# Will this change to a Trainium2 kernel pass its check?

The kernel runs 3 model parts in a row (wan, longf, mobilellm) on the 8 cores of one Trainium2 chip. It is written with Tile and Bass and kept as a source tree under src/, which a build step joins into one file. The check builds it, runs it in the instruction-level simulator with the race detector on, and compares the outputs with a reference. The source before the change passes.

## The change

~~~diff
--- a/src/wan/layer.py
+++ b/src/wan/layer.py
@@ -22,10 +22,11 @@
     k.tc.no_sync_barrier()
     norm1.modulate(k, hT, shift, scale)
     cos, sin = begin.angles(k, wide)
-    memT, ssq = memory.turn(k, k.stream["w_mem"].at(0, 0, D)), k.tile("w_ssq", [1, 640], F32)
+    ssq = k.tile("w_ssq", [1, 640], F32)
     enter("w_kv")
     k.tc.no_sync_barrier()
     kr = kvq.keys(k, hT, cos, sin, ssq)
+    memT = memory.turn(k, k.stream["w_mem"].at(0, 0, D))
     mem_keys = memory.keys(k, memT, ssq)
     sums = kvq.sum_keys(k, ssq)
     k.tc.no_sync_barrier()
--- a/src/wan/plan.py
+++ b/src/wan/plan.py
@@ -24,7 +24,7 @@
         Need("w_mod_all", 4 * 768, "w_start", "w_attn"),
         Need("w_mod01", 96, "w_start", "w_norm"),
         Need("w_gain", 4 * 12, "w_start", "w_q"),
-        Need("w_memT", 2 * D, "w_mem", "w_attn"),
+        Need("w_memT", 2 * D, "w_kv", "w_attn"),
         Need("w_mem_k", 4 * 384, "w_mem", "w_out"),
         Need("w_mem_sq", 2 * 384, "w_mem", "w_kv"),
         Need("w_ssq", 4 * 640, "w_mem", "w_q"),
@@ -83,7 +83,7 @@
     group = lambda name, last: Weight("w_w_" + name, D, [(0, 384, "w_mem")], last, source(name))
     return [Weight("w_w_mod01", D, [(0, 384, "w_start")], "w_norm", source("mod", 384, 0)),
             *(Weight(f"w_x{d}", 128, [(0, D, "w_start")], "w_kv", source("x", d)) for d in range(4)),
-            group("k", "w_kv"), Weight("w_mem", 128, [(0, D, "w_mem")], "w_norm", source("mem"))] + [
+            group("k", "w_kv"), Weight("w_mem", 128, [(0, D, "w_mem")], "w_kv", source("mem"))] + [
             group(n, "w_attn" if n == "cv" else "w_kv") for n in ("ck", "q", "v", "cv")] + [
             Weight("w_w_mod25", D, [(0, 768, "w_norm")], "w_attn", source("mod", 768, 3072)),
             Weight("w_w_o", D, even(D, ["w_norm"] * 4), "w_out", source("o", "rows"), 3),
~~~

## Review

The change moves memory.turn behind kvq.keys in src/wan/layer.py and alters two lifetimes in src/wan/plan.py. What does layer.py do around the moved call, and in which order are the phases entered?

~~~text
$ cat -n src/wan/layer.py | sed -n '1,75p'
1	from src.common.kernel import ALU, F32
2	from src.wan import attn_out, begin, cross, ffn, kvq, memory, modulation, norm1
3	from src.wan.attention import SelfAttention
4	from src.wan.config import D
5	def project(k, enter):
6	    act = modulation.silu(k)
7	    k.tc.no_sync_barrier()
8	    enter("w_start")
9	    raw = begin.load_angles(k)
10	    enter("w_mem")
11	    early = modulation.Slice(k, act, "w_w_mod01", 384)
12	    early.part(0, 0, 12)
13	    sent = early.send()
14	    rows = begin.early_vectors(k)
15	    x = [k.stream[f"w_x{d}"].at(0, 0, D) for d in range(4)]
16	    z = norm1.normalize(k, x)
17	    wide = begin.expand(k, raw)
18	    hT = norm1.turn(k, z)
19	    k.tc.no_sync_barrier()
20	    enter("w_norm")
21	    shift, scale = modulation.first(k, sent)
22	    k.tc.no_sync_barrier()
23	    norm1.modulate(k, hT, shift, scale)
24	    cos, sin = begin.angles(k, wide)
25	    memT, ssq = memory.turn(k, k.stream["w_mem"].at(0, 0, D)), k.tile("w_ssq", [1, 640], F32)
26	    enter("w_kv")
27	    k.tc.no_sync_barrier()
28	    kr = kvq.keys(k, hT, cos, sin, ssq)
29	    mem_keys = memory.keys(k, memT, ssq)
30	    sums = kvq.sum_keys(k, ssq)
31	    k.tc.no_sync_barrier()
32	    got = {}
33	    def finish_keys():
34	        k.tc.no_sync_barrier()
35	        got["rk"] = kvq.norms(k, sums)
36	        got["keys"] = kvq.swap_keys(k, kr, got["rk"])
37	        k.tc.no_sync_barrier()
38	    q, query_sums = kvq.queries(k, hT, cos, sin, finish_keys)
39	    k.tc.no_sync_barrier()
40	    values, xT = kvq.values(k, hT, rows), norm1.own(k, x)
41	    rq = kvq.query_scales(k, query_sums)
42	    v_theirs, arrived = kvq.swap_values(k, values)
43	    attention = SelfAttention(k, q, rq, got["keys"], (values, v_theirs))
44	    mem_values = memory.Values(k, memT, rows)
45	    share = lambda: memory.share(k, mem_keys, mem_values.pay, got["rk"][:, 512:640])
46	    return attention, arrived, xT, modulation.Slice(k, act, "w_w_mod25", 768), mem_values, share
47	def run(k, enter, later):
48	    attention, arrived, xT, late, mem_values, share = project(k, enter)
49	    enter("w_q", arrived)
50	    begin.late_vectors(k)
51	    enter("w_attn", arrived)
52	    got = {}
53	    def spare(i):
54	        if i < 8:
55	            late.part(i // 4 * 384, i % 4 * 3, 3)
56	        else:
57	            mem_values.part(i % 4 * 3, 3)
58	        if i == 7:
59	            got["rows"] = late.send()
60	    attention.run({i: lambda i=i: spare(i) for i in range(12)})
61	    arrived = attention.arrived
62	    passes = attn_out.Passes(k, k.stream["w_w_o"])
63	    mem = share()
64	    passes.add(attention.all[0], 0)
65	    k.tc.no_sync_barrier()
66	    k.columns.turn(k, "w_vec1")
67	    gate, shift2, scale2, gate2 = modulation.rest(k, got["rows"])
68	    for name, g in (("b_o", gate), ("b_down", gate2)):
69	        k.nc.vector.tensor_tensor(k.columns[name], k.columns[name], g, ALU.mult)
70	    x = attn_out.with_bias(k, "w_x_o", xT, "b_o")
71	    k.tc.no_sync_barrier()
72	    passes.add(attention.all[1], 1)
73	    passes.add(attention.all[2], 2, last=True)
74	    enter("w_out", arrived)
75	    k.tc.no_sync_barrier()
~~~

layer.py enters w_start, w_mem, w_norm, w_kv, w_q, w_attn, w_out in that order, and the changed line puts the turn after enter("w_kv") and kvq.keys. Which tiles does plan.py place, and with what lifetimes?

~~~text
$ cat -n src/wan/plan.py | sed -n '1,80p'
1	from concourse import bass
2	from src.common.arena import Need
3	from src.common.attend import unit_needs
4	from src.common.norm import norm_needs
5	from src.common.stream import Weight, even, plain
6	from src.wan.config import D, K, UNITS
7	def needs():
8	    n = [
9	        Need("w_vec0_rows", 256, "w_start", "w_mem"),
10	        Need("w_vec0", 4 * 93, "w_start", "w_cq"),
11	        Need("w_cond_rows", 256, "w_start", "w_start"),
12	        Need("w_rows", 2 * 384, "w_start", "w_attn"),
13	        Need("w_z", 8 * D, "w_start", "w_norm"),
14	        Need("row_stats", 4 * 128, "w_start", "w_norm"),
15	        *(Need(f"row{i}_{what}", 32, "w_start", "w_norm") for i in (0, 2) for what in ("mean_var", "rstd")),
16	        *(Need(f"row_low{d}", 32, "w_start", "w_norm") for d in range(2)),
17	        Need("w_cosn", 512, "w_start", "w_norm"),
18	        Need("w_sinn", 512, "w_start", "w_norm"),
19	        Need("w_wide_angles", 2048, "w_start", "w_norm"),
20	        Need("w_cos", 1024, "w_start", "w_q"),
21	        Need("w_sin", 1024, "w_start", "w_q"),
22	        Need("w_silu", 24, "w_start", "w_attn"),
23	        Need("w_mod_row", 4 * 768, "w_start", "w_attn"),
24	        Need("w_mod_all", 4 * 768, "w_start", "w_attn"),
25	        Need("w_mod01", 96, "w_start", "w_norm"),
26	        Need("w_gain", 4 * 12, "w_start", "w_q"),
27	        Need("w_memT", 2 * D, "w_mem", "w_attn"),
28	        Need("w_mem_k", 4 * 384, "w_mem", "w_out"),
29	        Need("w_mem_sq", 2 * 384, "w_mem", "w_kv"),
30	        Need("w_ssq", 4 * 640, "w_mem", "w_q"),
31	        Need("w_hT", 2 * K * 512, "w_norm", "w_q"),
32	        Need("w_xT", 2 * D, "w_kv", "w_out"),
33	        Need("w_kg", 2048, "w_kv", "w_q"),
34	        Need("w_sq", 2048, "w_kv", "w_q"),
35	        Need("w_t1", 2048, "w_kv", "w_q"),
36	        Need("w_t2", 2048, "w_kv", "w_q"),
37	        Need("w_kr", 3072, "w_kv", "w_kv"),
38	        Need("w_ssq_all", 4 * 640, "w_kv", "w_kv"),
39	        Need("w_ssq_q", 2048, "w_kv", "w_attn"),
40	        Need("w_ssq_q_all", 2048, "w_kv", "w_q"),
41	        Need("w_rq", 32, "w_kv", "w_out"),
42	        Need("w_rk", 4 * 640, "w_kv", "w_out"),
43	        Need("w_k_mine", 3072, "w_kv", "w_attn"),
44	        Need("w_k_theirs", 3072, "w_kv", "w_attn"),
45	        Need("w_v_mine", 3072, "w_kv", "w_attn"),
46	        Need("w_v_theirs", 3072, "w_kv", "w_attn"),
47	        Need("w_vec1_rows", 256, "w_q", "w_out"),
48	        Need("w_vec1", 4 * 72, "w_q", "l_qkv"),
49	        Need("w_q", 3072, "w_kv", "w_attn"),
50	        Need("w_mod25", 192, "w_attn", "l_attn"),
51	        Need("w_mem_pay", 1536, "w_attn", "w_cross"),
52	        Need("w_mem_kv", 8 * 1536, "w_attn", "w_cross"),
53	        Need("w_pT", 2 * 8192, "w_attn", "w_attn"),
54	        Need("w_mix", 3072, "w_attn", "w_out"),
55	        *(Need(f"w_mix_all{i}", 1024, "w_attn", "w_out") for i in range(3)),
56	        Need("w_x_o", 4 * D, "w_attn", "w_out"),
57	        Need("w_x1", 4 * D, "w_out", "w_cq"),
58	        Need("w_x1b", 2 * D, "w_out", "w_cq"),
59	        Need("w_x_co", 4 * D, "w_cq", "w_co"),
60	        Need("w_q2", 2 * D, "w_cq", "w_cross"),
61	        Need("w_q2_sq", 2 * D, "w_cq", "w_cross"),
62	        Need("w_rq2", 32, "w_cq", "w_cross"),
63	        Need("w_p2T", 2 * 2048, "w_cross", "w_cross"),
64	        Need("w_mix2", 2 * D, "w_cross", "w_co"),
65	        Need("w_x2", 4 * D, "w_co", "w_up"),
66	        Need("w_x2b", 2 * D, "w_co", "w_norm2"),
67	        *(Need(f"w_h2_{i}", 1024, "w_norm2", "w_up") for i in range(3)),
68	        Need("w_h2_both", 4 * D, "w_norm2", "w_up"),
69	        Need("w_x_down", 4 * D, "w_up", "l_attn"),
70	        Need("w_hid", 2 * UNITS * 256, "w_up", "l_qkv"),
71	        *(Need(f"w_part{i}", 1536, "w_down", "l_attn") for i in range(2)),
72	        *(Need(f"w_part_in{i}", 1536, "w_down", "l_attn") for i in range(2)),
73	        Need("w_ff", 4 * D, "w_down", "l_attn"),
74	        Need("w_y", D, "w_down", "l_attn"),
75	        Need("w_yT", 2 * D, "w_down", "m_out"),
76	        Need("w_yn", 2 * D, "l_attn", "m_end"),
77	    ]
78	    n += unit_needs("w_s", 2048, "w_attn", "w_attn", Need) + unit_needs("w_s2", 2048, "w_cross", "w_cross", Need)
79	    n += norm_needs("w_n2", K, 128, "w_norm2", "w_norm2", Need)
80	    return n + [x for w in weights(None) for x in w.needs()]
~~~

Which weights follow in plan.py?

~~~text
$ cat -n src/wan/plan.py | sed -n '80,140p'
80	    return n + [x for w in weights(None) for x in w.needs()]
81	def weights(k):
82	    source = _sources(k) if k else lambda name, *how: None
83	    group = lambda name, last: Weight("w_w_" + name, D, [(0, 384, "w_mem")], last, source(name))
84	    return [Weight("w_w_mod01", D, [(0, 384, "w_start")], "w_norm", source("mod", 384, 0)),
85	            *(Weight(f"w_x{d}", 128, [(0, D, "w_start")], "w_kv", source("x", d)) for d in range(4)),
86	            group("k", "w_kv"), Weight("w_mem", 128, [(0, D, "w_mem")], "w_norm", source("mem"))] + [
87	            group(n, "w_attn" if n == "cv" else "w_kv") for n in ("ck", "q", "v", "cv")] + [
88	            Weight("w_w_mod25", D, [(0, 768, "w_norm")], "w_attn", source("mod", 768, 3072)),
89	            Weight("w_w_o", D, even(D, ["w_norm"] * 4), "w_out", source("o", "rows"), 3),
90	            Weight("w_w_cq", D, even(D, ["w_kv", "w_kv", "w_attn", "w_attn"]), "w_cq", source("cq", "columns")),
91	            Weight("w_w_co", D, even(D, ["w_attn", "w_attn", "w_out", "w_out"]), "w_co", source("co", "rows"), 3),
92	            Weight("w_w_up", D, [(0, 640, "w_out"), (640, 640, "w_out"), (1280, 960, "w_cq")], "w_up", source("up")),
93	            Weight("w_w_down", 2240, even(D, ["w_cq", "w_cq", "w_up", "w_up"]), "l_qkv", source("down"))]
94	def _sources(k):
95	    ins, sync, rank = k.ins, k.nc.sync, k.rank
96	    r = rank.on(sync)
97	    peer = [rank.peer(sync, e) for e in range(4)]
98	    def source(name, how=None, base=0):
99	        if name in ("x", "mem"):
100	            ap = ins["wan_" + name]
101	            return (lambda j, n, lo, width: ap[bass.ds(peer[how] * 128, 128), :]) if name == "x" else plain(ap)
102	        ap = ins["wan_w_" + name]
103	        if name == "mod":
104	            return lambda j, n, lo, width: ap[j * 128:(j + n) * 128, bass.ds(r * how + base, how)]
105	        if how == "rows":
106	            return lambda j, n, lo, width: ap[bass.ds(peer[j // 3] * 384 + j % 3 * 128, n * 128), lo:lo + width]
107	        if how == "columns":
108	            return lambda j, n, lo, width: ap[j * 128:(j + n) * 128, bass.ds(peer[lo // 384] * 384, width)]
109	        return plain(ap)
110	    return source
~~~

memory.turn is the moved routine, named in layer.py line 25. Which PSUM tiles and SBUF tiles does it use?

~~~text
$ cat -n src/wan/memory.py | sed -n '1,80p'
1	from src.common import evacuate
2	from src.common.exchange import everyone
3	from src.common.kernel import ACT, ALU, F32, P
4	from src.common.matmul import accumulate, flip
5	from src.wan.config import K
6	def turn(k, mem):
7	    memT = k.tile("w_memT", [P, K, 128])
8	    for lo in (0, 8):
9	        n = min(8, K - lo)
10	        turned = k.banks.flip()
11	        for i in range(n):
12	            flip(k, turned[:, i * 128:i * 128 + 128], mem[:, (lo + i) * 128:(lo + i) * 128 + 128])
13	        evacuate.copy(k, memT[:, lo:lo + n, :], turned[:, 0:n * 128].rearrange("p (n t) -> p n t", n=n))
14	    return memT
15	def keys(k, memT, ssq):
16	    nc, cols, w = k.nc, k.columns, k.stream["w_w_ck"]
17	    gain, out, sq = k.tile("w_gain", [P, 3], F32), k.tile("w_mem_k", [P, 3, 128], F32), k.tile("w_mem_sq", [P, 3, 128])
18	    nc.vector.tensor_tensor(gain[:], cols["g_ckn"], cols["g_cqn"], ALU.mult)
19	    acc = k.banks.mm()
20	    for i in range(3):
21	        accumulate(k, acc[:, i * 128:i * 128 + 128], [(w.at(j, i * 128, 128), memT[:, j, :]) for j in range(K)])
22	    for i in range(3):
23	        part, bias = acc[:, i * 128:i * 128 + 128], cols.one("b_ck", i)
24	        nc.scalar.activation(sq[:, i, :], part, ACT.Square, bias=bias)
25	        nc.vector.tensor_scalar(out[:, i, :], part, bias, gain[:, i:i + 1], ALU.add, ALU.mult)
26	    sums = k.banks.flip(F32)
27	    accumulate(k, sums[0:1, 0:128], [(k.consts.ones[:, 0:1], sq[:, i, :]) for i in range(3)])
28	    nc.vector.tensor_copy(ssq[:, 512:640], sums[0:1, 0:128])
29	    return out
30	class Values:
31	    def __init__(self, k, memT, rows):
32	        self.k, self.memT, self.rows, self.acc = k, memT, rows, None
33	    def part(self, first, n):
34	        k = self.k
35	        if first == 0:
36	            self.acc, self.pay = k.banks.mm(), k.tile("w_mem_pay", [P, 768])
37	        out = self.acc[:, 0:384]
38	        for j in range(first, first + n):
39	            k.nc.tensor.matmul(out, lhsT=self.memT[:, j, :], rhs=k.stream["w_w_cv"].at(j, 0, 384), start=j == 0, stop=False)
40	        if first + n == K:
41	            k.nc.tensor.matmul(out, lhsT=k.consts.ones[32:33, :], rhs=self.rows[32:33, :], start=False, stop=True)
42	            k.nc.scalar.copy(self.pay[:, 384:768], out)
43	def share(k, keys, pay, rk):
44	    k.nc.vector.tensor_tensor(pay[:, 0:384].rearrange("p (i t) -> p i t", i=3), keys[:], rk.unsqueeze(1).to_broadcast([P, 3, 128]), ALU.mult)
45	    out = k.tile("w_mem_kv", [P, 8, 768])
46	    everyone(k, out, pay)
47	    return out
~~~

kvq.keys now runs before the turn, by the changed layer.py. What does keys use?

~~~text
$ cat -n src/wan/kvq.py | sed -n '1,80p'
1	from src.common import evacuate
2	from src.common.exchange import ACROSS, Send, exchange
3	from src.common.kernel import ACT, ALU, F32, P
4	from src.common.matmul import accumulate
5	from src.common.norm import root_inverse
6	from src.wan.config import D, EPS, K, LOG_SCALE
7	def turned(k, name, hT, cos, sin, bias, gain, sums):
8	    nc, w, cols = k.nc, k.stream["w_w_" + name], k.columns
9	    for i in range(3):
10	        acc = k.banks.mm()
11	        accumulate(k, acc[:], [(w.at(j, i * 128, 128), hT[:, j, :]) for j in range(K)])
12	        kg, sq = k.tile("w_kg", [P, 512], bufs=2), k.tile("w_sq", [P, 512], bufs=2)
13	        nc.vector.tensor_scalar(kg[:], acc[:], cols.one(bias, i), cols.one(gain, i), ALU.add, ALU.mult)
14	        nc.scalar.activation(sq[:], acc[:], ACT.Square, bias=cols.one(bias, i))
15	        nc.tensor.matmul(sums, lhsT=k.consts.ones[:, 0:1], rhs=sq[:], start=i == 0, stop=i == 2)
16	        rot = k.banks.flip(F32)
17	        nc.tensor.matmul(rot[:], lhsT=k.consts.turn_pairs, rhs=kg[:], start=True, stop=True)
18	        t1, t2 = k.tile("w_t1", [P, 512], bufs=2), k.tile("w_t2", [P, 512], bufs=2)
19	        nc.vector.tensor_tensor(t1[:], kg[:], cos[:], ALU.mult)
20	        nc.vector.tensor_tensor(t2[:], rot[:], sin[:], ALU.mult)
21	        yield i, t1, t2
22	def sum_group(k, out, src, tiles):
23	    width = src.shape[-1]
24	    sends = []
25	    for e in range(4):
26	        moves = [(out[e:e + 1, j * 128:j * 128 + 128], src[0:1, (j ^ e) * 128:(j ^ e) * 128 + 128]) for j in range(tiles)]
27	        if width > tiles * 128:
28	            moves.append((out[e:e + 1, tiles * 128:width], src[0:1, tiles * 128:width]))
29	        sends.append(Send(e, 0xF << 4 * e, *moves))
30	    return exchange(k, [out[:]], sends)
31	def keys(k, hT, cos, sin, ssq):
32	    kr, sums = k.tile("w_kr", [P, 3, 512]), k.banks.wide()
33	    for i, t1, t2 in turned(k, "k", hT, cos, sin, "b_k", "g_kn", sums[0:1, 0:512]):
34	        k.nc.vector.tensor_tensor(kr[:, i, :], t1[:], t2[:], ALU.add)
35	    k.nc.vector.tensor_copy(ssq[:, 0:512], sums[0:1, 0:512])
36	    return kr
37	def sum_keys(k, ssq):
38	    rows = k.tile("w_ssq_all", [4, 640], F32)
39	    sum_group(k, rows, ssq, 4)
40	    return rows
41	def norms(k, rows):
42	    rk, acc = k.tile("w_rk", [P, 640], F32), k.banks.wide()
43	    for lo, n in ((0, 512), (512, 128)):
44	        accumulate(k, acc[:, lo:lo + n], [(k.consts.ones32[0:4, :], rows[:, lo:lo + n])])
45	    root_inverse(k, rk[:], acc[:, 0:640], EPS, 1.0 / D)
46	    return rk
47	def values(k, hT, rows):
48	    mine = k.tile("w_v_mine", [P, 4, 384])
49	    for d in range(4):
50	        acc = k.banks.mm()
51	        accumulate(k, acc[:, 0:384], [(hT[:, j, d * 128:d * 128 + 128], k.stream["w_w_v"].at(j, 0, 384)) for j in range(K)] + [(k.consts.ones[0:1, :], rows[0:1, :])])
52	        evacuate.copy(k, mine[:, d, :], acc[:, 0:384])
53	    return mine
54	def swap_keys(k, kr, rk):
55	    mine, theirs = k.tile("w_k_mine", [P, 3, 512]), k.tile("w_k_theirs", [P, 3, 512])
56	    for i in range(3):
57	        k.nc.vector.tensor_tensor(mine[:, i, :], kr[:, i, :], rk[:, 0:512], ALU.mult)
58	    swap_halves(k, theirs, mine)
59	    return mine, theirs
60	def swap_values(k, mine):
61	    theirs = k.tile("w_v_theirs", [P, 4, 384])
62	    return theirs, swap_halves(k, theirs, mine)
63	def swap_halves(k, theirs, mine):
64	    flat = lambda t: t[:].rearrange("p a b -> p (a b)")
65	    return exchange(k, [theirs[:]], [Send(4, ACROSS, (flat(theirs), flat(mine)))])
66	def queries(k, hT, cos, sin, between):
67	    q, sums = k.tile("w_q", [P, 3, 512]), k.banks.wide()
68	    for i, t1, t2 in turned(k, "q", hT, cos, sin, "b_q", "g_qn", sums[0:1, 0:512]):
69	        k.nc.vector.tensor_tensor(q[:, i, :], t1[:], t2[:], ALU.add)
70	        if i == 1:
71	            between()
72	    ssq, rows = k.tile("w_ssq_q", [1, 512], F32), k.tile("w_ssq_q_all", [4, 512], F32)
73	    k.nc.vector.tensor_copy(ssq[:], sums[0:1, 0:512])
74	    sum_group(k, rows, ssq, 4)
75	    return q, rows
76	def query_scales(k, sums):
77	    rows, rq, acc = sums, k.tile("w_rq", [P, 4], F32), k.banks.flip(F32)
78	    for d in range(4):
79	        accumulate(k, acc[:, d:d + 1], [(rows[:, d * 128:d * 128 + 128], k.consts.ones32[0:4, 0:1])])
80	    root_inverse(k, rq[:], acc[:, 0:4], EPS, 1.0 / D, LOG_SCALE)
~~~

Placement and streams are likely set in a common folder. Which files does src/ hold?

~~~text
$ wc -l src/*
     1 src/NAME
   206 src/build.py
    51 src/common/arena.py
    51 src/common/attend.py
    10 src/common/banks.py
    34 src/common/columns.py
    32 src/common/consts.py
    17 src/common/evacuate.py
    73 src/common/exchange.py
    12 src/common/handover.py
    13 src/common/kernel.py
    14 src/common/later.py
    12 src/common/matmul.py
    48 src/common/norm.py
    47 src/common/output.py
    33 src/common/pipeline.py
    10 src/common/rank.py
    44 src/common/section.py
    48 src/common/stream.py
     4 src/common/tables.py
    30 src/longf/attention.py
    15 src/longf/attn_out.py
    24 src/longf/begin.py
     6 src/longf/config.py
    28 src/longf/ffn.py
    28 src/longf/layer.py
    20 src/longf/norms.py
    43 src/longf/plan.py
    56 src/longf/qkv.py
     9 src/main.py
    42 src/mobilellm/attention.py
    15 src/mobilellm/attn_out.py
    26 src/mobilellm/begin.py
     6 src/mobilellm/config.py
    36 src/mobilellm/ffn.py
    19 src/mobilellm/layer.py
    47 src/mobilellm/plan.py
     7 src/mobilellm/project.py
    61 src/mobilellm/qkv.py
    51 src/schedule.py
    38 src/wan/attention.py
    48 src/wan/attn_out.py
    38 src/wan/begin.py
    13 src/wan/config.py
    50 src/wan/cross.py
    78 src/wan/ffn.py
    81 src/wan/kvq.py
    93 src/wan/layer.py
    47 src/wan/memory.py
    43 src/wan/modulation.py
    39 src/wan/norm1.py
   110 src/wan/plan.py
  2007 total
~~~

src/ has a common folder with arena.py, stream.py and banks.py. memory.turn allocates w_memT and flips through k.banks.flip; keys holds k.banks.wide() for its sums. How does the arena turn the lifetimes of a Need into addresses?

~~~text
$ cat -n src/common/arena.py | sed -n '1,51p'
1	import math
2	import random
3	from concourse import mybir
4	ALIGN = 32
5	class Need:
6	    def __init__(self, name, size, first, last):
7	        self.name, self.size, self.first, self.last = name, -(-size // ALIGN) * ALIGN, first, last
8	def _fit(needs, at, room, top):
9	    placed, offsets = [], {}
10	    for n in needs:
11	        a, b = at[n.first], at[n.last]
12	        busy = sorted((o, o + m.size) for o, m in placed if at[m.first] <= b and a <= at[m.last])
13	        holes, spot = [], 0
14	        for lo, hi in busy + [(room, room)]:
15	            if spot + n.size <= lo:
16	                holes.append((spot, lo))
17	            spot = max(spot, hi)
18	        if not holes:
19	            return None, n
20	        spot = holes[-1][1] - n.size if n.name in top else holes[0][0]
21	        placed.append((spot, n))
22	        offsets[n.name] = spot
23	    return offsets, None
24	def pack(needs, stages, room, tries=3000):
25	    at = {s: i for i, s in enumerate(stages)}
26	    assert len({n.name for n in needs}) == len(needs), sorted(n.name for n in needs)
27	    for i, s in enumerate(stages):
28	        live = sum(n.size for n in needs if at[n.first] <= i <= at[n.last])
29	        assert live <= room, f"{s}: {live} of {room} bytes, largest {[(n.name, n.size) for n in sorted(needs, key=lambda n: -n.size) if at[n.first] <= i <= at[n.last]][:12]}"
30	    stuck = {}
31	    for seed in range(tries):
32	        rng = random.Random(seed)
33	        span = {n.name: at[n.last] - at[n.first] + 1 for n in needs}
34	        weight = {n.name: n.size * (rng.uniform(0.3, 1.7) * span[n.name] ** rng.choice((0, 0.3, 0.6)) if seed else 1.0) for n in needs}
35	        top = {n.name for n in needs if seed % 3 and (span[n.name] > 3 if seed % 3 == 1 else rng.random() < 0.3)}
36	        for name in stuck:
37	            weight[name] *= rng.uniform(0.8, 1 + stuck[name])
38	        offsets, missing = _fit(sorted(needs, key=lambda n: (-weight[n.name], at[n.first], n.name)), at, room, top)
39	        if offsets:
40	            return offsets
41	        stuck[missing.name] = min(stuck.get(missing.name, 0) + 0.2, 4)
42	    raise AssertionError(f"no packing found: {stuck}")
43	class Arena:
44	    def __init__(self, pool, needs, stages, room):
45	        self.pool, self.sizes = pool, {n.name: n.size for n in needs}
46	        self.offsets = pack(needs, stages, room)
47	    def tile(self, name, shape, dtype, bufs=1):
48	        each = math.prod(shape[1:]) * mybir.dt.size(dtype)
49	        each = -(-each // ALIGN) * ALIGN
50	        assert bufs * each <= self.sizes[name], f"{name}: {bufs} x {each} bytes, planned {self.sizes[name]}"
51	        return self.pool.tile(shape, dtype, name=name, tag=name, bufs=bufs, offset=self.offsets[name])
~~~

arena.py packs by inclusive stage lifetimes and line 29 asserts that live bytes at each stage fit the room; offsets are fixed, so tiles with disjoint stages may share bytes. How does stream.py place and load a weight?

~~~text
$ cat -n src/common/stream.py | sed -n '1,48p'
1	from src.common.arena import Need
2	from src.common.kernel import BF16, P, behind
3	RING, PIECE = 16, 3072
4	class Weight:
5	    def __init__(self, name, rows, cuts, last, source, run=99):
6	        self.name, self.rows, self.cuts, self.last, self.source, self.run = name, rows, cuts, last, source, run
7	        self.n, self.tiles = -(-rows // P), {}
8	    def needs(self):
9	        return [Need(f"{self.name}.{lo}", 2 * self.n * width, stage, self.last) for lo, width, stage in self.cuts]
10	    def over(self, lo=0, hi=1 << 30):
11	        return [self.tiles[first] for first, width, _ in self.cuts if first < hi and lo < first + width]
12	    def at(self, j, lo, width):
13	        first, _, _ = next(c for c in self.cuts if c[0] <= lo and lo + width <= c[0] + c[1])
14	        return self.tiles[first][0:min(P, self.rows - P * j), j, lo - first:lo - first + width]
15	def even(columns, stages):
16	    width = columns // len(stages)
17	    assert width * len(stages) == columns
18	    return [(i * width, width, s) for i, s in enumerate(stages)]
19	class Stream:
20	    def __init__(self, k, weights):
21	        self.k, self.weights, self.count = k, {w.name: w for w in weights}, 0
22	        self.after = None
23	        self.ring = [k.tc.alloc_semaphore(f"stream{i}") for i in range(RING)]
24	    def at(self, stage, after=None):
25	        self.after = after
26	        for w in self.weights.values():
27	            for lo, width, when in w.cuts:
28	                if when == stage:
29	                    self._load(w, lo, width)
30	    def _load(self, w, lo, width):
31	        tile = w.tiles[lo] = self.k.tile(f"{w.name}.{lo}", [P, w.n, width], BF16)
32	        step, full = min(w.run, max(1, round(PIECE / (2 * width)))), w.rows // P
33	        pieces = [(tile[:, j:min(j + step, full), :], w.source(j, min(step, full - j), lo, width)) for j in range(0, full, step)]
34	        if w.rows % P:
35	            pieces.append((tile[0:w.rows % P, full:full + 1, :], w.source(full, 1, lo, width)))
36	        self.group(f"{w.name}.{lo}", [(out, src.rearrange("(k p) n -> p k n", p=out.shape[0])) for out, src in pieces], [tile])
37	    def group(self, name, moves, tiles, queue=None):
38	        sem = self.ring[self.count % RING]
39	        self.count += 1
40	        with self.k.tc.tile_critical(name=name, done={(sem, 16 * len(moves)): tiles}):
41	            if self.after is not None:
42	                behind(self.k, self.k.tc.active_crit_inst, self.after, "the stream rests beside an exchange")
43	            for out, src in moves:
44	                (queue or self.k.nc.sync).dma_start(out=out, in_=src).then_inc(sem, 16)
45	    def __getitem__(self, name):
46	        return self.weights[name]
47	def plain(ap):
48	    return lambda j, n, lo, width: ap[j * P:min((j + n) * P, ap.shape[0]), lo:lo + width]
~~~

What are the room and the enter function in schedule.py?

~~~text
$ cat -n src/schedule.py | sed -n '1,51p'
1	from contextlib import ExitStack
2	from src.common.arena import Arena, Need
3	from src.common.banks import Banks
4	from src.common.columns import Columns
5	from src.common.consts import Consts
6	from src.common.later import Later
7	from src.common.output import LastStore, Store
8	from src.common.rank import Rank
9	from src.common.section import Semaphores
10	from src.common.stream import Stream
11	from src.longf import config as longf_config
12	from src.longf import layer as longf_layer
13	from src.longf import plan as longf_plan
14	from src.longf import qkv as longf_qkv
15	from src.mobilellm import config as mobilellm_config
16	from src.mobilellm import layer as mobilellm_layer
17	from src.mobilellm import plan as mobilellm_plan
18	from src.mobilellm import qkv as mobilellm_qkv
19	from src.wan import config as wan_config
20	from src.wan import layer as wan_layer
21	from src.wan import plan as wan_plan
22	ROOM = 212800
23	STAGES = wan_config.STAGES + longf_config.STAGES + mobilellm_config.STAGES
24	def needs():
25	    own = [
26	        Need("consts32", 2048, "w_start", "w_start"),
27	        Need("consts", 1024, "w_start", "m_end"),
28	        Need("ones32", 512, "w_start", "w_q"),
29	        Need("eye32", 32, "w_start", "w_cq"),
30	        Need("small", 32, "w_start", "m_end"),
31	    ]
32	    return own + wan_plan.needs() + longf_plan.needs() + mobilellm_plan.needs()
33	def run(k):
34	    with ExitStack() as stack:
35	        sbuf = stack.enter_context(k.tc.sbuf_pool(name="arena", bufs=1))
36	        psum = stack.enter_context(k.tc.psum_pool(name="banks", bufs=1))
37	        k.arena, k.banks, k.rank, k.columns = Arena(sbuf, needs(), STAGES, ROOM), Banks(psum), Rank(), Columns()
38	        k.stream = Stream(k, wan_plan.weights(k) + longf_plan.weights(k) + mobilellm_plan.weights(k))
39	        k.sections = Semaphores(k)
40	        k.rank.on(k.nc.gpsimd)
41	        k.consts = Consts(k)
42	        later = Later()
43	        y = wan_layer.run(k, k.stream.at, later)
44	        x = longf_qkv.take(k, y.handed())
45	        y, tiles, first = longf_layer.run(k, k.stream.at, x, later, y)
46	        x = mobilellm_qkv.take(k, y)
47	        second, last = Store(k, 1, "l_yn", 6, 80), LastStore(k, 2, "m_yn", 9, 64)
48	        mobilellm_layer.run(k, k.stream.at, x, later, tiles, first, second, last)
49	        second.write(k.nc.sync)
50	        last.send(0, 64, 64)
51	        last.write(k.nc.sync, k.nc.scalar)
~~~

schedule.py sets ROOM to 212800 and stream.at as enter; w_mem is still loaded at stage w_mem, so stream.py line 39 counts the ring in the same order. Which bank pools does banks.py define?

~~~text
$ grep -rnE . src/common/banks.py
1:from src.common.kernel import BF16, F32, P
2:class Banks:
3:    def __init__(self, pool):
4:        self.pool = pool
5:    def wide(self):
6:        return self.pool.tile([P, 1024], F32, name="wide", tag="wide", bufs=2)
7:    def mm(self):
8:        return self.pool.tile([P, 512], F32, name="mm", tag="mm", bufs=2)
9:    def flip(self, dtype=BF16):
10:        return self.pool.tile([P, 1024 if dtype == BF16 else 512], dtype, name="flip", tag="flip", bufs=2)
~~~

banks.py gives two buffers each to wide, mm and flip. What are the stage names and sizes D and K in the wan config?

~~~text
$ grep -rnE . src/wan/config.py
1:import math
2:D = 1536
3:K, EPS, LOG_SCALE = D // 128, 1e-6, math.log(0.088388348)
4:HIDDEN, UNITS = 2240, 18
5:STAGES = ["w_start", "w_mem", "w_norm", "w_kv", "w_q", "w_attn", "w_out", "w_cq", "w_cross", "w_co", "w_norm2", "w_up", "w_down", "w_end"]
6:def shards():
7:    group, half, pair = ("core_b", "hbm"), "core_a", "hbm"
8:    spec = {"wan_" + n: (half, None) for n in ("x", "mem", "cos", "sin")}
9:    spec |= {"wan_w_" + n: (None, group) for n in ("q", "k", "v", "ck", "cv")}
10:    spec |= {"wan_" + n: (group,) for n in ("b_q", "b_k", "b_v", "b_ck", "b_cv", "g_qn", "g_kn", "g_cqn", "g_ckn")}
11:    return spec | {"wan_w_up": (None, pair), "wan_b_up": (pair,), "wan_w_down": (pair, None)}
12:def units(u):
13:    return min(128, HIDDEN - 128 * u)
~~~

Stages run w_start, w_mem, w_norm, w_kv, w_q, w_attn. What do the docs say about tiles placed by offset?

~~~text
$ grep -rnE 'done=|offset=|overlap|reuse_waits|released when|stale' docs
(library or docs, not printed)
~~~

The grep pointed to docs/trainium-docs/programming-models/02-tile.md line 48: overlapping offset tiles are allowed and first writes wait for earlier users. Packing fragmentation stays open, because the search of arena.py was not executed. Does the changed kernel build and pass?

## Verdict

1. The change moves memory.turn from w_norm to after kvq.keys in w_kv, starts w_memT at w_kv and keeps w_mem until w_kv.
2. Shared bytes: arena.py line 12 separates inclusive lives. w_mem is read by the turn before w_q is entered; w_memT is first written after w_kv and last read by Values in w_attn. 02-tile.md line 48 makes first writes wait for earlier users, so moved offsets gain waits. This closes it for local tiles.
3. Ring semaphores: w_mem still loads at w_mem, so the order is unchanged.
4. Banks: flip has two buffers (banks.py line 10); keys is finished with its sums before the turn and each flip is evacuated at once. The dependencies follow program order, so no cycle appears.
5. Values: memory.keys reads w_memT after the turn, and the same transposes run.
6. The heaviest risk is memory. w_kv previously held 202304 bytes by the listed needs; w_mem adds 3072, giving 205376 of 212800. The sum fits, but fragmentation over up to 3000 packing tries was not worked out and stays open. A packing likely exists, because w_memT's life shrinks.

Forecast: passes.

## The check

~~~text
tile_stack_wan_longf_mobilellm.py: 50 modules, 1853 lines
Relative error of output 0 in the simulator: 2.211e-03
Relative error of output 1 in the simulator: 4.350e-03
Relative error of output 2 in the simulator: 5.190e-03
1 passed
~~~

## What the pass rests on

The changed kernel passed, so the packing left open found room. Safety rests most on the life of w_mem reaching w_kv, since the turn reads it after the w_kv loads and keys' tiles. What does 02-tile.md say happens when an overlapped tile is used after its bytes are placed anew?

~~~text
$ cat -n docs/trainium-docs/programming-models/02-tile.md | sed -n '46,76p'
(library or docs, not printed)
~~~

02-tile.md line 48 has a tile's first write wait for the last use of the tiles written before it on those bytes. Ending w_mem at w_mem in src/wan/plan.py frees its bytes to tiles such as w_hT, w_w_mod25, w_w_o and w_w_cq. Does the build still find an order?

The last stage of w_mem keeps its 3072 bytes from tiles written before memory.turn reads them in layer.py after line 27. With the life ended at w_mem, arena.py line 12 may give those bytes to w_hT, w_w_mod25 or w_w_o, all written ahead of a no_sync_barrier that the turn stands behind. Tile makes such a first write wait for the last use of w_mem, which is the turn, while the barrier keeps that write ahead of the turn. The scheduler should find this cycle at the build.

~~~diff
--- a/src/wan/plan.py
+++ b/src/wan/plan.py
@@ -83,7 +83,7 @@
     group = lambda name, last: Weight("w_w_" + name, D, [(0, 384, "w_mem")], last, source(name))
     return [Weight("w_w_mod01", D, [(0, 384, "w_start")], "w_norm", source("mod", 384, 0)),
             *(Weight(f"w_x{d}", 128, [(0, D, "w_start")], "w_kv", source("x", d)) for d in range(4)),
-            group("k", "w_kv"), Weight("w_mem", 128, [(0, D, "w_mem")], "w_kv", source("mem"))] + [
+            group("k", "w_kv"), Weight("w_mem", 128, [(0, D, "w_mem")], "w_mem", source("mem"))] + [
             group(n, "w_attn" if n == "cv" else "w_kv") for n in ("ck", "q", "v", "cv")] + [
             Weight("w_w_mod25", D, [(0, 768, "w_norm")], "w_attn", source("mod", 768, 3072)),
             Weight("w_w_o", D, even(D, ["w_norm"] * 4), "w_out", source("o", "rows"), 3),
~~~

Deadlock at the build is likely: Tile's scheduler should report a tile waiting for a slot or release on the bytes of w_mem, likely w_hT or a weight of w_norm or w_kv. The simulator likely never starts.

~~~text
tile_stack_wan_longf_mobilellm.py: 50 modules, 1853 lines
E   concourse.bass_interp.DeadlockException: Deadlock detected!
E   Tile w_w_o.768_379 (needed by I-12439, InstRemoteWaitInc from src/common/stream.py:40) is waiting for a slot of tag 'w_w_o.768' (without tag= or offset=, a tile's tag is its name) of pool 'arena' (bufs=1); live tiles on the bytes of that tag's free slots: w_mem.0_177.
E   If tiles on the same bytes must be live at the same time, give one of them other bytes, for example with offset= or a larger ring window.
Core 0 deadlocked waiting for tile slot w_w_o.768_379 (space=SB, bytes=1179648, tag=Some("w_w_o.768_arena_95")) in I-12439
(cores stuck: [0]; every core's waits and its program are in check.log)
1 failed
~~~

## Why

In the changed kernel w_mem is planned in src/wan/plan.py until w_kv, the stage in which layer.py calls memory.turn, its reader. Line 12 of src/common/arena.py keeps needs with meeting stages on separate bytes, so no weight loaded at w_norm lies on w_mem. With only that end moved back to stage w_mem, Tile's scheduler stopped the build: w_w_o.768, loaded at w_norm and so traced before the turn, waited for bytes on which w_mem.0 was live. That try cut two stages and kept the barriers, so the runs isolate neither an end at w_norm, nor the barriers' part, nor the later start of w_memT. In these runs the build held where w_mem's planned life reached the stage of its read by memory.turn, and failed where it ended before.

Read before the verdict: src/wan/layer.py:1-75, src/wan/plan.py:1-80, src/wan/plan.py:80-140, src/wan/memory.py:1-80, src/wan/kvq.py:1-80, src/common/arena.py:1-51, src/common/stream.py:1-48, src/schedule.py:1-51.
